# Will this change to a Trainium2 kernel pass its check?

The kernel runs 3 model parts in a row (vith, stable3, phimoe) on the 8 cores of one Trainium2 chip. It is written with Tile and Bass and kept as a source tree under src/, which a build step joins into one file. The check builds it, runs it in the instruction-level simulator with the race detector on, and compares the outputs with a reference. The source before the change passes.

## The change

~~~diff
--- a/src/schedule.py
+++ b/src/schedule.py
@@ -34,7 +34,7 @@
     env.qkT = env.place("vith.qkT")
     attend.pad(env, env.qkT, 2)
     k.make_columns(0)
-    warm.pe(env, 16, 7)
+    warm.pe(env, 22, 7)
     front.begin(env)
 def constants(env):
     env.consts.rest()
@@ -47,15 +47,16 @@
     front.run(env, constants)
     for g in c.GROUPS:
         ln2.open_exchanges(env, g)
+        ln2.clear(env, g)
     attn.run(env, fold.Bias(env, (attend.MIX, *attend.WEIGHTS)).steps())
     for g in c.GROUPS:
         oproj.begin(env, g)
     for n in range(3):
         oproj.piece(env, c.Z, n)
-    down.open_exchanges(env, c.Z)
     h2 = ln2.normalize(env, c.Z)
     oproj.piece(env, c.R, 0)
     ln2.turned(env, c.Z, h2)
+    down.open_exchanges(env, c.Z)
     ln2.keep(env, c.Z)
     oproj.piece(env, c.R, 1)
     oproj.piece(env, c.R, 2)
--- a/src/vith/front.py
+++ b/src/vith/front.py
@@ -46,16 +46,16 @@
     r[1].stats()
     r[0].normalize("dve")
     r[1].normalize("dve")
-    r[2].stats()
 def run(env, constants):
     r, qk = env.rows, {}
     turn_pair(env, r[0:2])
+    r[2].stats()
     r[3].stats()
     r[2].normalize()
     qk[0] = products(env, 0)
     r[3].normalize()
+    qk[1] = products(env, 1)
     r[4].stats()
-    qk[1] = products(env, 1)
     turn_pair(env, r[2:4])
     heads(env, 0, qk[0])
     r[5].stats()
--- a/src/vith/ln2.py
+++ b/src/vith/ln2.py
@@ -27,7 +27,14 @@
         env.moves[g, "h2T", x].gather(h2T, "R p k j -> S p R k j")
 def keep(env, g):
     x1 = env.x1[g][:].rearrange("p n d -> p (n d)")[:, 0:c.DIM]
-    hi, lo = env.x1_parts[g] = env.place(g.buf("x1_hi")), env.place(g.buf("x1_lo"))
-    mm.copy(env, "act", hi[:], x1)
-    env.nc.vector.tensor_sub(lo[:], x1, hi[:])
+    hi, lo = env.x1_parts[g]
+    mm.copy(env, "act", hi[0:g.own, :], x1)
+    env.nc.vector.tensor_sub(lo[0:g.own, :], x1, hi[0:g.own, :])
+    env.nc.vector.tensor_add(lo[0:g.own, :], lo[0:g.own, :], env.b_down[0:g.own, :])
+def clear(env, g):
+    env.x1_parts[g] = env.place(g.buf("x1_hi")), env.place(g.buf("x1_lo"))
+    for part in env.x1_parts[g]:
+        for row in (32, 64):
+            if row >= g.own:
+                env.nc.gpsimd.memset(part[row:row * 2, :], 0.0)
 
--- a/src/vith/load.py
+++ b/src/vith/load.py
@@ -18,7 +18,7 @@
         Load(A, (A[:], w_o[:, 0:128, :].rearrange("r p d -> p r d"))),
         Load(B, *((B[16 * r:16 * r + 16, :, :], w_o[r, 128:160, :].rearrange("(x b) d -> b x d", b=16)) for r in range(8))),
         Load(env.b_o, (env.b_o[:], env.ins["vith_b_o"][:].unsqueeze(0))),
-        Load(env.b_down, (env.b_down[:], env.ins["vith_b_down"][:].unsqueeze(0))),
+        Load(env.b_down, (env.b_down[:], env.ins["vith_b_down"][:].partition_broadcast(64))),
         Load(env.w_up, (env.w_up[:], rows_of(env.ins["vith_w_up"]))),
         Load(env.w_down, (env.w_down[:], rows_of(env.ins["vith_w_down"]))),
     ]
--- a/src/vith/plan.py
+++ b/src/vith/plan.py
@@ -14,14 +14,14 @@
     Buf("vith.w_oA", (P, 8, c.DIM), BF16, "start", "vith.oproj.r"),
     Buf("vith.w_oB", (P, 2, c.DIM), BF16, "start", "vith.oproj.r"),
     Buf("vith.b_o", (1, c.DIM), BF16, "start", "vith.oproj.r"),
-    Buf("vith.b_down", (1, c.DIM), BF16, "start", "stable3.first"),
+    Buf("vith.b_down", (64, c.DIM), BF16, "start", "vith.up.z"),
     Buf("vith.w_up", (P, c.KT, c.FF), BF16, "start", "vith.up.r"),
     Buf("vith.w_down", (P, c.FT, c.DIM), BF16, "start", "vith.down.r"),
 )
 def _group(g):
     def at(stage):
         return "stable3.qkv" if (stage, g) == ("reduce", c.R) else f"vith.{stage}.{g.name}"
-    last = "stable3.reduce" if g is c.Z else at("reduce")
+    last = "stable3.reduce" if g is c.Z else "phimoe.hand"
     turned = at("ln2") if g is c.Z else "vith.up.z"
     return (
         Buf(g.buf("pT"), (P, c.HEADS, c.TILES, g.tokens), BF16, "vith.attn.z", at("attn")),
@@ -30,8 +30,8 @@
         Buf(g.buf("gotA"), (P, 8, g.own), BF16, "start", at("oproj")),
         Buf(g.buf("gotB"), (P, 2, g.own), BF16, "start", at("oproj")),
         Buf(g.buf("x_own"), (g.own, c.DIM), BF16, "start", at("oproj")),
-        Buf(g.buf("x1_hi"), (g.own, c.DIM), BF16, at("oproj"), at("reduce")),
-        Buf(g.buf("x1_lo"), (g.own, c.DIM), BF16, at("oproj"), at("reduce")),
+        Buf(g.buf("x1_hi"), (P, c.DIM), BF16, "vith.attn.z", at("reduce")),
+        Buf(g.buf("x1_lo"), (P, c.DIM), BF16, "vith.attn.z", at("reduce")),
         Buf(g.buf("h2"), (g.own, c.DIM), BF16, at("ln2"), turned),
         Buf(g.buf("h2T"), (P, c.KT // 2, g.own), BF16, at("ln2"), turned, 2),
         Buf(g.buf("h2T_all"), (P, 8, c.KT // 2, g.own), BF16, "vith.attn.z", at("up"), 2),
--- a/src/vith/reduce.py
+++ b/src/vith/reduce.py
@@ -9,9 +9,8 @@
     def begin(self, m):
         env, g, (at, width) = self.env, self.g, c.cuts()[m]
         ps, cols = env.bank(self.banks[m], [g.own, width], name="y0"), slice(at, at + width)
-        env.nc.tensor.matmul(ps[:], env.consts.ones[0:1, 0:g.own], env.b_down[:, cols], start=True, stop=False)
-        for x1 in env.x1_parts[g]:
-            env.nc.tensor.matmul(ps[:], env.consts.ident[0:g.own, 0:g.own], x1[:, cols], start=False, stop=False)
+        for n, x1 in enumerate(env.x1_parts[g]):
+            env.nc.tensor.matmul(ps[:], env.consts.ident[:, 0:g.own], x1[:, cols], start=n == 0, stop=False)
         self.ps[m] = ps
     def finish(self, m):
         env, g, (at, width) = self.env, self.g, c.cuts()[m]
~~~

## Review

The change moves x1_hi and x1_lo to 128-row tiles cleared early, folds b_down into x1_lo, and reorders front and down steps. This look reads the plan of buffers: which stage ends and starts bound x1_hi, x1_lo and b_down, and which buffers share the span?

~~~text
$ cat -n src/vith/plan.py | sed -n '1,80p'
1	from src.common.arena import Buf
2	from src.common.env import BF16, P
3	from src.vith import config as c
4	ONCE = (
5	    Buf("vith.x", (P, c.DIM), BF16, "start", "vith.qkv", 6),
6	    Buf("vith.xn", (P, c.DIM), BF16, "vith.qkv", "vith.qkv", 4),
7	    Buf("vith.hT", (P, c.KT, c.TOKENS), BF16, "vith.qkv", "vith.qkv"),
8	    Buf("vith.w_qkv", (P, 3, c.KT, 160), BF16, "start", "vith.qkv"),
9	    Buf("vith.b_qkv", (1, c.QKV), BF16, "start", "vith.qkv"),
10	    Buf("vith.qk", (P, 320), BF16, "vith.qkv", "vith.qkv", 3),
11	    Buf("vith.v", (P, c.TILES, c.HEADS, c.HD + 1), BF16, "vith.qkv", "vith.attn.r"),
12	    Buf("vith.qkT", (P, 4, c.TOKENS), BF16, "start", "vith.attn.r"),
13	    Buf("vith.mix", (P, 160), BF16, "vith.attn.z", "vith.attn.r", 3),
14	    Buf("vith.w_oA", (P, 8, c.DIM), BF16, "start", "vith.oproj.r"),
15	    Buf("vith.w_oB", (P, 2, c.DIM), BF16, "start", "vith.oproj.r"),
16	    Buf("vith.b_o", (1, c.DIM), BF16, "start", "vith.oproj.r"),
17	    Buf("vith.b_down", (1, c.DIM), BF16, "start", "stable3.first"),
18	    Buf("vith.w_up", (P, c.KT, c.FF), BF16, "start", "vith.up.r"),
19	    Buf("vith.w_down", (P, c.FT, c.DIM), BF16, "start", "vith.down.r"),
20	)
21	def _group(g):
22	    def at(stage):
23	        return "stable3.qkv" if (stage, g) == ("reduce", c.R) else f"vith.{stage}.{g.name}"
24	    last = "stable3.reduce" if g is c.Z else at("reduce")
25	    turned = at("ln2") if g is c.Z else "vith.up.z"
26	    return (
27	        Buf(g.buf("pT"), (P, c.HEADS, c.TILES, g.tokens), BF16, "vith.attn.z", at("attn")),
28	        Buf(g.buf("mixA"), (P, 8, g.own), BF16, at("attn"), at("oproj")),
29	        Buf(g.buf("mixB"), (32, 8, g.own), BF16, at("attn"), at("oproj")),
30	        Buf(g.buf("gotA"), (P, 8, g.own), BF16, "start", at("oproj")),
31	        Buf(g.buf("gotB"), (P, 2, g.own), BF16, "start", at("oproj")),
32	        Buf(g.buf("x_own"), (g.own, c.DIM), BF16, "start", at("oproj")),
33	        Buf(g.buf("x1_hi"), (g.own, c.DIM), BF16, at("oproj"), at("reduce")),
34	        Buf(g.buf("x1_lo"), (g.own, c.DIM), BF16, at("oproj"), at("reduce")),
35	        Buf(g.buf("h2"), (g.own, c.DIM), BF16, at("ln2"), turned),
36	        Buf(g.buf("h2T"), (P, c.KT // 2, g.own), BF16, at("ln2"), turned, 2),
37	        Buf(g.buf("h2T_all"), (P, 8, c.KT // 2, g.own), BF16, "vith.attn.z", at("up"), 2),
38	        Buf(g.buf("hidT"), (P, c.FT, g.tokens), BF16, at("up"), at("down")),
39	        Buf(g.buf("part"), (P, g.tiles, 512), BF16, at("down"), at("reduce"), 3),
40	        Buf(g.buf("got"), (P, g.tiles, 512), BF16, "vith.ln2.z", at("reduce"), 3),
41	        Buf(g.buf("y0"), (P, c.DIM), BF16, "vith.ln2.r", last),
42	    )
43	BUFFERS = ONCE + _group(c.Z) + _group(c.R)
~~~

The plan gives each buffer a first and last stage; b_down now ends at vith.up.z while ln2.keep reads it for both groups. This look asks in which order the schedule emits ln2.keep and the up stage for both groups.

~~~text
$ cat -n src/schedule.py | sed -n '1,80p'
1	import concourse.bass as bass
2	from concourse import mybir
3	from src.common import attend, consts, warm
4	from src.common.arena import Arena
5	from src.common.consts import Consts
6	from src.common.rank0 import Rank0
7	from src.common.stream import Stream
8	from src.phimoe import config as mc, hand as moe_hand, layer as moe, load as moe_load, plan as moe_plan, route
9	from src.stable3 import fold, hand as lm_hand, layer, load as lm_load, oproj as lm_oproj, plan as lm_plan, reduce as lm_reduce
10	from src.vith import attn, config as c, down, front, ln2, load, oproj, plan, reduce, up
11	PE, ACT, DVE, POOL = (getattr(mybir.EngineType, name) for name in ("PE", "Activation", "DVE", "Pool"))
12	SBUF_BYTES = 205 * 1024
13	def run(env, stack):
14	    tc, nc = env.tc, env.nc
15	    bufs = consts.BUFFERS + warm.BUFFERS + plan.BUFFERS + lm_plan.BUFFERS + moe_plan.BUFFERS
16	    sbuf = stack.enter_context(tc.tile_pool(name="arena", bufs=1))
17	    psum = stack.enter_context(tc.tile_pool(name="banks", bufs=1, space=bass.MemoryType.PSUM))
18	    env.small = stack.enter_context(tc.tile_pool(name="small", bufs=4))
19	    env.arena = Arena(sbuf, psum, bufs, SBUF_BYTES)
20	    print("arena peak", env.arena.peak)
21	    env.stream, env.rank0, env.moves = Stream(env), Rank0(env), {}
22	    env.x1, env.x1_parts, env.h2T_all, env.hidT, env.got, env.y0, env.got_mix, env.got3, env.w_in = {}, {}, {}, {}, {}, {}, {}, {}, {}
23	    with tc.manual_schedule(engines={PE, ACT, DVE, POOL}):
24	        begin(env)
25	        vith(env)
26	        stable3(env)
27	        phimoe(env)
28	def begin(env):
29	    env.consts = k = Consts(env)
30	    warm.begin(env)
31	    env.stream.start([k.columns_load(0)] + load.first(env) + [k.columns_load(1)] + lm_load.qkv(env) + load.rest(env) + lm_load.rest(env)
32	                     + moe_load.gates(env))
33	    load.own_rows(env)
34	    env.qkT = env.place("vith.qkT")
35	    attend.pad(env, env.qkT, 2)
36	    k.make_columns(0)
37	    warm.pe(env, 16, 7)
38	    front.begin(env)
39	def constants(env):
40	    env.consts.rest()
41	    env.consts.make_columns(1)
42	    fold.columns(env)
43	    for g in c.GROUPS:
44	        attn.open_exchange(env, g)
45	    route.constants(env)
46	def vith(env):
47	    front.run(env, constants)
48	    for g in c.GROUPS:
49	        ln2.open_exchanges(env, g)
50	    attn.run(env, fold.Bias(env, (attend.MIX, *attend.WEIGHTS)).steps())
51	    for g in c.GROUPS:
52	        oproj.begin(env, g)
53	    for n in range(3):
54	        oproj.piece(env, c.Z, n)
55	    down.open_exchanges(env, c.Z)
56	    h2 = ln2.normalize(env, c.Z)
57	    oproj.piece(env, c.R, 0)
58	    ln2.turned(env, c.Z, h2)
59	    ln2.keep(env, c.Z)
60	    oproj.piece(env, c.R, 1)
61	    oproj.piece(env, c.R, 2)
62	    h2 = ln2.normalize(env, c.R)
63	    warm.pe(env, 20, 7)
64	    up.run(env, c.Z, [lambda: ln2.turned(env, c.R, h2), lambda: ln2.keep(env, c.R)], fold.weight_steps(env),
65	           lambda last: env.stream.start(moe_load.up(env, 0), after=last))
66	    lm_hand.open_exchanges(env)
67	    down.open_exchanges(env, c.R)
68	    layer.begin(env)
69	    sums = reduce.Reduce(env, c.Z, (0, 1, 2))
70	    down.run(env, c.Z, [lambda m=m: sums.begin(m) for m in range(3)])
71	    up.run(env, c.R)
72	    moe.prepare(env)
73	    for m in range(3):
74	        sums.finish(m)
75	    warm.pe(env, 8, 3)
76	    lm_hand.run(env, env.y0[c.Z][0:c.Z.own, :], 6)
77	    down.run(env, c.R)
78	    warm.pe(env, 8, 6)
79	def stable3(env):
80	    for half in range(2):
~~~

schedule.py line 64 puts ln2.keep of R inside the Z up stage. The plan lines name stages but not how they become addresses. This look asks how Arena turns lifetimes into offsets and refuses excess bytes.

~~~text
$ cat -n src/common/arena.py | sed -n '1,80p'
1	import random
2	from dataclasses import dataclass
3	from concourse import mybir
4	from src.common import clock
5	BANK = 2048
6	GRAIN = 64
7	@dataclass(frozen=True)
8	class Buf:
9	    name: str
10	    shape: tuple
11	    dtype: object
12	    first: str
13	    last: str
14	    copies: int = 1
15	    @property
16	    def bytes(self):
17	        n = mybir.dt.size(self.dtype)
18	        for d in self.shape[1:]:
19	            n *= d
20	        return -(-n // GRAIN) * GRAIN
21	    @property
22	    def life(self):
23	        return clock.at(self.first), clock.at(self.last)
24	def _fit(bufs):
25	    placed, offsets = [], {}
26	    for b in bufs:
27	        size, (lo, hi) = b.bytes * b.copies, b.life
28	        assert lo <= hi, f"{b.name}: lives backwards"
29	        at = 0
30	        for o, n in sorted((o, n) for o, n, (s, e) in placed if s <= hi and lo <= e):
31	            if at + size <= o:
32	                break
33	            at = max(at, o + n)
34	        placed.append((at, size, (lo, hi)))
35	        offsets[b.name] = at
36	    return offsets, max(o + n for o, n, _ in placed)
37	def solve(bufs, limit):
38	    rng = random.Random(1)
39	    by_size = sorted(bufs, key=lambda b: (-b.bytes * b.copies, b.name))
40	    best = _fit(by_size)
41	    for _ in range(400):
42	        if best[1] <= limit:
43	            break
44	        best = min(best, _fit(sorted(by_size, key=lambda b: -b.bytes * b.copies * rng.uniform(0.5, 2))), key=lambda f: f[1])
45	    assert best[1] <= limit, f"the buffers need {best[1]} bytes of {limit}"
46	    return best
47	class Arena:
48	    def __init__(self, sbuf, psum, bufs, limit):
49	        self.sbuf, self.psum = sbuf, psum
50	        self.bufs = {b.name: b for b in bufs}
51	        assert len(self.bufs) == len(bufs), "two buffers of one name"
52	        self.offsets, self.peak = solve(bufs, limit)
53	        self.count = 0
54	    def place(self, name, copy=0):
55	        b = self.bufs[name]
56	        assert 0 <= copy < b.copies
57	        self.count += 1
58	        label = f"{name.replace('.', '_')}_{self.count}"
59	        return self.sbuf.tile(list(b.shape), b.dtype, name=label, tag=label, offset=self.offsets[name] + copy * b.bytes)
60	    def bank(self, first, shape, dtype, name="ps"):
61	        self.count += 1
62	        label = f"{name}_{self.count}"
63	        return self.psum.tile(list(shape), dtype, name=label, tag=label, offset=first * BANK)
~~~

The previous look went to src/common/arena.py for the placement rule. This look asks for the full stage order in src/common/clock.py, which decides which of x1_hi, x1_lo and b_down overlap in time with others.

~~~text
$ cat -n src/common/clock.py | sed -n '1,20p'
1	STAGES = (
2	    "start",
3	    "vith.qkv", "vith.attn.z", "vith.attn.r",
4	    "vith.oproj.z", "vith.ln2.z", "vith.oproj.r", "vith.ln2.r",
5	    "vith.up.z", "vith.down.z", "vith.up.r", "vith.reduce.z", "stable3.hand", "vith.down.r",
6	    "stable3.qkv", "stable3.first", "stable3.attn", "phimoe.hand",
7	    "phimoe.up", "stable3.reduce", "phimoe.down", "phimoe.reduce",
8	    "end",
9	)
10	def at(stage):
11	    return STAGES.index(stage)
~~~

The lines read so far give placement and stages but not the sizes. This look asks for g.own, g.tokens and the cuts in src/vith/config.py, to see which rows the new clear covers for each group.

~~~text
$ cat -n src/vith/config.py | sed -n '1,60p'
1	from dataclasses import dataclass
2	TOKENS, DIM = 768, 1280
3	TILES, KT = TOKENS // 128, DIM // 128
4	HEADS, HD = 2, 80
5	QKV = 3 * HEADS * HD
6	FF, FT = 640, 5
7	EPS, SCALE = 1e-6, 0.111803399
8	@dataclass(frozen=True)
9	class Group:
10	    name: str
11	    first: int
12	    tiles: int
13	    @property
14	    def own(self):
15	        return 16 * self.tiles
16	    @property
17	    def tokens(self):
18	        return 128 * self.tiles
19	    @property
20	    def cols(self):
21	        return slice(128 * self.first, 128 * (self.first + self.tiles))
22	    def buf(self, name):
23	        return f"vith.{name}.{self.name}"
24	Z, R = Group("z", 2, 4), Group("r", 0, 2)
25	GROUPS = (Z, R)
26	def cuts(width=DIM, step=512):
27	    return [(c, min(step, width - c)) for c in range(0, width, step)]
~~~

Z.own is 64 and R.own is 32, so clear zeroes rows 64 to 127 for Z and 32 to 127 for R. Hazards: shared bytes of x1_hi, x1_lo and b_down; the moved open_exchanges. This look asks for the bytes and lifetimes of the buffers in src/stable3/plan.py, which share the arena.

~~~text
$ cat -n src/stable3/plan.py | sed -n '1,45p'
1	from src.common.arena import Buf
2	from src.common.env import BF16, F32, P
3	from src.stable3 import config as c
4	BUFFERS = (
5	    Buf("stable3.w_lo", (P, 3, c.KT, c.WIDTH), BF16, "start", "stable3.first"),
6	    Buf("stable3.w_hi", (P, 3, c.KT, c.WIDTH), BF16, "start", "vith.down.z"),
7	    Buf("stable3.b_cols", (P, 2 * c.KT, 32), BF16, "start", "vith.qkv"),
8	    Buf("stable3.bias", (P, 3 * c.WIDTH), BF16, "start", "stable3.first"),
9	    Buf("stable3.w_o", (P, 3, c.DIM), BF16, "start", "phimoe.hand"),
10	    Buf("stable3.trig", (P, 2, c.TILES, c.ROPE), BF16, "start", "stable3.first"),
11	    Buf("stable3.zn", (c.OWN, c.HALF), BF16, "stable3.hand", "stable3.hand"),
12	    Buf("stable3.zT", (P, c.KT // 2, c.OWN), BF16, "stable3.hand", "stable3.hand", 2),
13	    Buf("stable3.zT_all", (P, 8, c.KT // 2, c.OWN), BF16, "vith.up.z", "stable3.qkv", 2),
14	    Buf("stable3.hT", (P, c.KT, P), BF16, "stable3.hand", "stable3.first", c.TILES),
15	    Buf("stable3.qk", (P, 2 * c.HEADS, c.HD), BF16, "stable3.qkv", "stable3.first", 4),
16	    Buf("stable3.turned", (P, 4, 2 * c.HEADS, c.ROPE), BF16, "stable3.qkv", "stable3.first", 2),
17	    Buf("stable3.v", (P, c.TILES, c.HEADS, c.HD + 1), BF16, "vith.down.z", "stable3.attn"),
18	    Buf("stable3.qkT", (P, 2 * c.HEADS, c.TOKENS), BF16, "vith.down.z", "stable3.attn"),
19	    Buf("stable3.pT", (P, c.HEADS, c.PT[-1]), BF16, "stable3.first", "stable3.attn"),
20	    Buf("stable3.mix", (P, c.WIDTH), BF16, "stable3.first", "stable3.attn", 2),
21	    Buf("stable3.mixT", (P, 3, c.TOKENS), BF16, "vith.down.z", "phimoe.hand"),
22	    Buf("stable3.part.0", (P, 2, c.DIM // 2), BF16, "stable3.first", "phimoe.hand", 2),
23	    Buf("stable3.got.0", (P, 2, c.DIM // 2), BF16, "vith.up.r", "phimoe.hand", 2),
24	    Buf("stable3.part.1", (P, 2, c.DIM // 2), BF16, "stable3.attn", "stable3.reduce", 2),
25	    Buf("stable3.got.1", (P, 2, c.DIM // 2), BF16, "stable3.first", "stable3.reduce", 2),
26	    Buf("stable3.y1.0", (P, c.DIM), BF16, "stable3.first", "phimoe.reduce"),
27	    Buf("stable3.y1.1", (P, c.DIM), BF16, "stable3.reduce", "phimoe.reduce"),
28	)
~~~

This look asks which docs lines state how Tile orders accesses to overlapping tiles at fixed offsets.

~~~text
$ grep -rnE 'offset=|manual_schedule|overlap|entry barrier|entry_barrier|start partition|partition_broadcast|starting partition' docs
(library or docs, not printed)
~~~

The docs pointed to docs/trainium-docs/programming-models/02-tile.md lines 48 to 71. stable3.b_cols ends at vith.qkv, where x1_hi may now follow. Does src/stable3/fold.py read b_cols in steps of attn.run, after clear?

~~~text
$ cat -n src/stable3/fold.py | sed -n '1,75p'
1	from concourse import mybir
2	from src.common import mm
3	from src.common.env import F32
4	from src.stable3 import config as c
5	OP = mybir.AluOpType
6	ACT = mybir.ActivationFunctionType
7	STRIP = 32
8	def columns(env):
9	    b = env.b_cols = env.place("stable3.b_cols")
10	    env.nc.gpsimd.memset(b[:], 0.0)
11	    at = env.consts.first_column("stable3_b_a")
12	    env.nc.gpsimd.tensor_copy(b[:, :, 0], env.consts.columns[:, at:at + 2 * c.KT])
13	class Bias:
14	    def __init__(self, env, banks):
15	        self.env, self.banks = env, banks
16	        self.rows = env.bias3 = env.place("stable3.bias")
17	    def steps(self):
18	        return [lambda n=n, m=m: self._step(n, m) for n in range(3) for m in range(5)]
19	    def _step(self, n, m):
20	        env = self.env
21	        if m == 0:
22	            self.ps = env.bank(self.banks[n], [128, c.WIDTH], F32, "bias3")
23	        for x in range(4):
24	            k = 5 * x + m
25	            w = (env.w_lo, env.w_hi)[k // c.KT][:, n, k % c.KT, :]
26	            env.nc.tensor.matmul(self.ps[x * STRIP:(x + 1) * STRIP, :], env.b_cols[:, k, :], w, start=m == 0, stop=m == 4)
27	        if m == 4:
28	            mm.copy(env, "act", self.rows[:, n * c.WIDTH:(n + 1) * c.WIDTH], self.ps[:])
29	def weight_steps(env):
30	    return [lambda k=k: _weight(env, k) for k in range(c.KT)]
31	def _weight(env, k):
32	    lo, hi, gain = env.w_lo[:, :, k, :], env.w_hi[:, :, k, :], env.consts.column
33	    env.nc.scalar.activation(lo, lo, ACT.Copy, scale=gain("stable3_g_a", k))
34	    env.nc.vector.scalar_tensor_tensor(lo, hi, gain("stable3_g_a", c.KT + k), lo, op0=OP.mult, op1=OP.add)
~~~

The fold lines were asked about b_cols. The docs page 02-tile.md, lines 48 to 71, was named by the earlier grep. This look asks which waits Tile adds for overlapping tiles, and what happens when an older tile is used after a newer one is written.

~~~text
$ cat -n docs/trainium-docs/programming-models/02-tile.md | sed -n '46,72p'
(library or docs, not printed)
~~~

fold.py line 26 reads b_cols in steps handed to attn.run, past its declared vith.qkv, and 02-tile.md (line 48) says of tiles placed by offset that the first write to one waits for the last use of the tiles written before it on the same bytes. If x1_hi lands on b_cols, the Pool memset waits for PE. Does src/vith/attn.py make PE need Pool before the steps end?

~~~text
$ cat -n src/vith/attn.py | sed -n '1,70p'
1	from concourse import mybir
2	from src.common import attend, mm, turn
3	from src.common.env import BF16
4	from src.common.exchange import Exchange
5	from src.vith import config as c
6	ACT = mybir.ActivationFunctionType
7	class Unit:
8	    def __init__(self, env, g, heads):
9	        self.env, self.g, self.heads = env, g, heads
10	        self.q, self.k = env.qkT, env.qkT[:, c.HEADS:, :]
11	    def fronts(self):
12	        self.m = self.env.small.tile([128, len(self.heads), self.g.tiles], BF16, name="row_max")
13	        return [lambda x=x, n=n: self._front(x, n) for x in range(len(self.heads)) for n in range(self.g.tiles)]
14	    def backs(self):
15	        if self.heads[0] == 0:
16	            self.env.pT[self.g] = self.env.place(self.g.buf("pT"))
17	        return [lambda j=j: self._back(j) for j in range(c.TILES)]
18	    def _front(self, x, n):
19	        env, h, here = self.env, self.heads[x], slice((self.g.first + n) * 128, (self.g.first + n + 1) * 128)
20	        ps = env.bank(attend.SCORES[n % 2], [128, 2, 512], name="s_tr")
21	        for y in range(2):
22	            env.nc.tensor.matmul(ps[:, y, 0:384], self.q[:, h, here], self.k[:, h, y * 384:(y + 1) * 384], start=True, stop=True)
23	        attend.row_max(env, self.m[:, x, n:n + 1], ps[:, :, 0:384])
24	    def rows(self):
25	        env, g, first = self.env, self.g, self.heads[0]
26	        ps = env.bank(attend.ROWS, [128, len(self.heads), g.tokens], name="max_row")
27	        row = ps[attend.ROW:attend.ROW + 1, :, :]
28	        for x in range(len(self.heads)):
29	            for n in range(g.tiles):
30	                attend.max_to_row(env, row[:, x, n * 128:(n + 1) * 128], self.m[:, x, n:n + 1])
31	        mm.copy(env, "act", self.q[attend.ROW:attend.ROW + 1, first:first + len(self.heads), g.cols], row)
32	    def _back(self, j):
33	        env, first, n = self.env, self.heads[0], len(self.heads)
34	        ps = env.bank(attend.WEIGHTS[j % 2], [128, n, self.g.tokens], name="s_rt")
35	        for x, h in enumerate(self.heads):
36	            env.nc.tensor.matmul(ps[:, x, :], self.k[:, h, j * 128:(j + 1) * 128], self.q[:, h, self.g.cols], start=True, stop=True)
37	        attend.weights(env, env.pT[self.g][:, first:first + n, j, :], ps[:], c.SCALE)
38	class Mix:
39	    def __init__(self, env, g):
40	        self.env, self.g, self.rows = env, g, {}
41	        self.sendA, self.sendB = env.place(g.buf("mixA")), env.place(g.buf("mixB"))
42	    def values(self, n):
43	        env, pT = self.env, self.env.pT[self.g]
44	        ps = env.bank((attend.MIX, attend.SCORES[0])[n % 2], [128, c.HEADS, c.HD + 1], name="mix")
45	        for h in range(c.HEADS):
46	            mm.group(env, ps[:, h, :], [(pT[:, h, j, n * 128:(n + 1) * 128], env.v[:, j, h, :]) for j in range(c.TILES)])
47	        rows = self.rows[n] = env.place("vith.mix", n % 3)
48	        attend.divide(env, rows[:].rearrange("p (h e) -> p h e", h=c.HEADS), ps[:], c.HEADS, c.HD)
49	    def turn(self, n):
50	        env, rows = self.env, self.rows[n]
51	        pt = env.bank((attend.SCORES[1], attend.SCORES[1] + 1)[n % 2], [128, 2, 128], BF16, "mixT")
52	        turn.block(env, pt[:, 0, :], rows[:, 0:128])
53	        turn.block(env, pt[0:32, 1, :], rows[:, 128:160])
54	        own = slice(16 * n, 16 * n + 16)
55	        mm.copy(env, "act", self.sendA[:, :, own], pt[:, 0, :].rearrange("p (s b) -> p s b", b=16))
56	        mm.copy(env, "dve", self.sendB[:, :, own], pt[0:32, 1, :].rearrange("p (s b) -> p s b", b=16))
57	    def send(self):
58	        self.env.moves[self.g, "mix"].send(("rearrange", self.sendA, "R p S j -> S p R j", {}),
59	                                           ("rearrange", self.sendB, "R (x b) S j -> S (R b) x j", {"b": 16}))
60	def open_exchange(env, g):
61	    env.got_mix[g] = env.place(g.buf("gotA")), env.place(g.buf("gotB"))
62	    env.moves[g, "mix"] = Exchange(env, *env.got_mix[g])
63	def run(env, fillers):
64	    env.pT = {}
65	    z0, z1, r = Unit(env, c.Z, (0,)), Unit(env, c.Z, (1,)), Unit(env, c.R, (0, 1))
66	    attend.weave(z0.fronts(), fillers)
67	    front = z1.fronts()
68	    front[0]()
69	    z0.rows()
70	    attend.weave(front[1:], z0.backs())
~~~

attn.py line 66 weaves the bias steps with the first fronts, so a Pool instruction that those fronts need could close a cycle. This look asks in src/common/attend.py how weave mixes the fillers with the fronts, on which engine row_max runs, and which banks the fronts use beside the bias steps.

~~~text
$ cat -n src/common/attend.py | sed -n '1,60p'
1	from concourse import mybir
2	from src.common import mm, turn
3	from src.common.env import BF16, F32
4	OP = mybir.AluOpType
5	AX = mybir.AxisListType
6	ACT = mybir.ActivationFunctionType
7	ROW = 96
8	SCORES, WEIGHTS, ROWS, MIX = (0, 2), (4, 5), 6, 7
9	def pad(env, qkT, heads):
10	    env.nc.gpsimd.memset(qkT[64:128, :, :], 0.0)
11	    env.nc.gpsimd.memset(qkT[ROW:ROW + 1, heads:2 * heads, :], 1.0)
12	def row_max(env, out, scores):
13	    axis = AX.XY if len(scores.shape) == 3 and out.shape[-1] == 1 else AX.X
14	    env.nc.vector.tensor_reduce(out, scores, axis=axis, op=OP.max)
15	def max_to_row(env, ps, m):
16	    env.nc.tensor.matmul(ps, m, env.consts.neg_ident[:], start=True, stop=True)
17	def weights(env, out, scores, scale):
18	    env.nc.scalar.activation(out, scores, ACT.Exp, scale=scale)
19	def divide(env, out, ps, heads, width):
20	    inv = env.small.tile([128, heads, 1], F32, name="inv")
21	    env.nc.vector.reciprocal(inv[:], ps[:, :, width:width + 1])
22	    env.nc.vector.tensor_mul(out, ps[:, :, 0:width], inv[:].to_broadcast([128, heads, width]))
23	def weave(fronts, backs):
24	    total, done = len(fronts), 0
25	    for n, back in enumerate(backs):
26	        while done < total and done * len(backs) <= n * total:
27	            fronts[done]()
28	            done += 1
29	        back()
30	    for front in fronts[done:]:
31	        front()
~~~

The weave lines were asked of attend.py. This look asks how src/common/consts.py fills ident over its 128 rows, since the identity matmul now contracts all rows.

~~~text
$ cat -n src/common/consts.py | sed -n '1,80p'
1	from concourse import mybir
2	from src.common.arena import Buf
3	from src.common.env import BF16, F32, P
4	from src.common.stream import Load
5	OP = mybir.AluOpType
6	MASKED = -1.0e30
7	COLUMNS = (
8	    ("vith_g_a", 10), ("vith_b_a", 10), ("vith_g_m", 10), ("vith_b_m", 10), ("vith_b_up", 5),
9	    ("stable3_g_a", 20), ("stable3_b_a", 20), ("phimoe_g_m", 16), ("phimoe_b_m", 16),
10	)
11	WIDTH = sum(n for _, n in COLUMNS)
12	SEL, EARLY = 48, 2
13	BUFFERS = (
14	    Buf("ident", (P, P), BF16, "start", "end"),
15	    Buf("neg_ident", (P, P), BF16, "start", "stable3.attn"),
16	    Buf("ones", (1, P), BF16, "start", "end"),
17	    Buf("neg_half", (P, 1), F32, "start", "end"),
18	    Buf("sel", (P, 2 * SEL + 16), BF16, "start", "end"),
19	    Buf("mask_tr", (P, P), BF16, "start", "stable3.attn"),
20	    Buf("mask_rt", (P, P), BF16, "start", "stable3.attn"),
21	    Buf("raw", (P, WIDTH), BF16, "start", "vith.attn.z", 2),
22	    Buf("columns", (P, WIDTH), F32, "start", "end"),
23	    Buf("strips", (P, P), BF16, "start", "stable3.first"),
24	)
25	class Consts:
26	    raw = {}
27	    def __init__(self, env):
28	        nc, self.env = env.nc, env
29	        self.ident = env.place("ident")
30	        nc.gpsimd.memset(self.ident[:], 0.0)
31	        self._ones_at(self.ident[:], [0])
32	        self.neg_half, self.ones = env.place("neg_half"), env.place("ones")
33	        nc.gpsimd.memset(self.neg_half[:], -0.5)
34	        nc.gpsimd.memset(self.ones[:], 1.0)
35	        self.columns = env.place("columns")
36	    def rest(self):
37	        env, nc = self.env, self.env.nc
38	        self.neg_ident = env.place("neg_ident")
39	        nc.gpsimd.tensor_scalar_mul(self.neg_ident[:], self.ident[:], -1.0)
40	        self.sel = env.place("sel")
41	        nc.gpsimd.memset(self.sel[:], 0.0)
42	        self._ones_at(self.sel[:, SEL:SEL + 16], [16 * r for r in range(8)])
43	        self.mask_tr = self._mask(env.place("mask_tr"), 1, -1)
44	        self.mask_rt = self._mask(env.place("mask_rt"), -1, 1)
45	        self.strips = env.place("strips")
46	        nc.gpsimd.memset(self.strips[:], 0.0)
47	        for p in range(0, P, 32):
48	            nc.gpsimd.memset(self.strips[p:p + 1, :], 1.0)
49	    def _ones_at(self, ap, firsts):
50	        for first in firsts:
51	            self.env.nc.gpsimd.affine_select(out=ap, in_=ap, compare_op=OP.not_equal, fill=1.0, base=-first,
52	                                             pattern=[[-1, ap.shape[1]]], channel_multiplier=1)
53	    def _mask(self, tile, rows, cols):
54	        self.env.nc.gpsimd.memset(tile[:], 0.0)
55	        self.env.nc.gpsimd.affine_select(out=tile[:], in_=tile[:], compare_op=OP.is_ge, fill=MASKED, base=0,
56	                                         pattern=[[cols, P]], channel_multiplier=rows)
57	        return tile
58	    def window(self, index, width):
59	        return self.sel[:, SEL - 16 * index:SEL - 16 * index + width]
60	    def columns_load(self, part):
61	        raw, at, pieces = self.env.place("raw", part), 0, []
62	        for n, (name, tiles) in enumerate(COLUMNS):
63	            vector, cols = self.env.ins[name][:], raw[:, at:at + tiles]
64	            at += tiles
65	            if (n >= EARLY) != part:
66	                continue
67	            if name.startswith("stable3"):
68	                pieces.append((cols.rearrange("p (h k) -> p h k", h=2), vector.rearrange("(h p k) -> p h k", h=2, p=P)))
69	            else:
70	                pieces.append((cols, vector.rearrange("(p k) -> p k", p=P)))
71	        self.raw[part] = raw
72	        return Load(raw, *pieces, queue="act")
73	    def make_columns(self, part):
74	        first = sum(tiles for _, tiles in COLUMNS[:EARLY])
75	        cols = slice(first, WIDTH) if part else slice(0, first)
76	        self.env.nc.gpsimd.tensor_copy(self.columns[:, cols], self.raw[part][:, cols])
77	    def first_column(self, name):
78	        at = 0
79	        for other, n in COLUMNS:
80	            if other == name:
~~~

consts.py lines 29 to 31 zero and fill ident over 128 rows, and attend.py lines 12 to 31 put no Pool work in the fronts. Still open: the final layout and the semaphore turns of collectives. Does the changed kernel pass the check?

## Verdict

1. The change clears x1_hi and x1_lo below own rows on Pool at vith.attn.z, adds b_down into x1_lo and contracts 128 rows of ident.
2. Unwritten rows: Z.own is 64 and R.own is 32, so clear writes 64-127, or 32-63 and 64-127; keep writes the rest. ident is zeroed and filled over 128 rows (consts.py 29-31), so the sum is unchanged apart from one bf16 rounding.
3. Lifetimes: keep of R runs as the second hook of the Z up stage (schedule.py line 64), inside vith.up.z, where b_down now ends.
4. Heaviest risk: b_cols is declared until vith.qkv but fold.py line 26 reads it in attn.run. If x1 parts land on it, the memset waits for PE (02-tile.md line 48). attend.weave runs these fillers among the first fronts, before mix sends, and row_max is on DVE, so this likely gives a delay and no cycle.
5. down.open_exchanges of Z now follows ln2.turned. Collective semaphore turns were not read and stay open, likely harmless.
6. Memory: buffer bytes are unchanged; the exact layout was not computed and stays open, likely within 205 KiB.

Forecast: passes.

## The check

~~~text
tile_stack_vith_stable3_phimoe.py: 44 modules, 1471 lines
Relative error of output 0 in the simulator: 3.467e-03
Relative error of output 1 in the simulator: 5.079e-03
Relative error of output 2 in the simulator: 6.134e-03
1 passed
~~~

## What the pass rests on

The check printed 1 passed with relative errors of 3.467e-03, 5.079e-03 and 6.134e-03, so the changed kernel passes; it does not show why. The new matmul of reduce.py contracts all 128 rows of x1_hi and x1_lo. Does the read in Reduce.begin need clear's memset of rows 32 to 63 for group R?

For group R own is 32, keep writes rows 0 to 31 of x1_hi and x1_lo, and clear writes rows 32 to 63 and 64 to 127 with two memsets each. The changed matmul in Reduce.begin reads all 128 rows. Without the memset of rows 32 to 63 these rows hold no bytes written through those tiles; the zero rows of ident would not excuse the read. The simulator should stop on a read of uninitialized or foreign SBUF bytes in Reduce.begin for R. Group Z needs the memset of rows 64 to 127, which stays, and should stay right.

~~~diff
--- a/src/vith/ln2.py
+++ b/src/vith/ln2.py
@@ -34,7 +34,7 @@
 def clear(env, g):
     env.x1_parts[g] = env.place(g.buf("x1_hi")), env.place(g.buf("x1_lo"))
     for part in env.x1_parts[g]:
-        for row in (32, 64):
+        for row in (64,):
             if row >= g.own:
                 env.nc.gpsimd.memset(part[row:row * 2, :], 0.0)
 
~~~

Bad read: the build succeeds, and the simulator reports uninitialized or conflicting bytes in rows 32 to 63 of x1_hi of group R at the first matmul of Reduce.begin in src/vith/reduce.py, reached from the stable3 first half.

~~~text
tile_stack_vith_stable3_phimoe.py: 44 modules, 1471 lines
E   concourse.bass_interp.WorkerFailure: Worker process crashed during simulation: 1 (exit code 1), 2 (exit code 1), 3 (exit code 1), 4 (exit code 1), 5 (exit code 1), 6 (exit code 1), 7 (exit code 1), 8 (exit code 1)
E   Worker 1 raised RuntimeError: Attempt to read data for sbuf tensor vith_x1_hi_r_85_641 (id: 90) accessed memory that's partially uninitialized [len(self.mem_ids) = 252]
E   caused by RuntimeError: in instruction I-2006: OpDebugInfo(OpDebugInfoData { op_name: None, tensorizer_id: None, filename: Some("tile_stack_vith_stable3_phimoe.py"), lineno: Some(1289), bass_funcname: Some("vith_reduce__Reduce.begin"), kernel_name: Some("test_tile_stack_vith_stable3_phimoe:timed_kernel"), 
E   (The other workers' errors are in this exception's `raised`, and on stderr.)
1 failed
~~~

## Why

In src/vith/ln2.py, clear zeroes rows g.own to 127 of x1_hi and x1_lo and keep writes rows 0 to g.own - 1, so the 128-row matmuls of Reduce.begin in src/vith/reduce.py find each row written through its own tile. With the memset of rows 32 to 63 taken out for both tiles of group R, worker 1 stopped in Reduce.begin on partially uninitialized memory of vith_x1_hi_r; x1_lo was not tried apart. The runs do not isolate the shorter life of b_down, the longer life of R's y0, the moved down.open_exchanges of Z or the new order in front.py.

Before the change and in the version that passed, the rows of x1_hi and x1_lo that Reduce.begin contracted had been written through those tiles; with rows 32 to 63 of group R left unwritten, the run failed.

Read before the verdict: src/vith/plan.py:1-80, src/schedule.py:1-80, src/common/arena.py:1-80, src/common/clock.py:1-20, src/vith/config.py:1-60, src/stable3/plan.py:1-45, src/stable3/fold.py:1-75, docs/trainium-docs/programming-models/02-tile.md:46-72, src/vith/attn.py:1-70, src/common/attend.py:1-60, src/common/consts.py:1-80.
